# Will this change to a Trainium2 kernel pass its check?

The kernel runs 4 model parts in a row (deberta, vae, musicgen, opt350) on the 8 cores of one Trainium2 chip. It is written with Tile and Bass and kept as a source tree under src/, which a build step joins into one file. The check builds it, runs it in the instruction-level simulator with the race detector on, and compares the outputs with a reference. The source before the change passes.

## The change

~~~diff
--- a/src/common/vectors.py
+++ b/src/common/vectors.py
@@ -18,8 +18,9 @@
         if any(e[4] < P for e in self.entries):
             nc.vector.memset(rows[:n_rows, :], 0.0)
         for key, source, skip, n, width, columns in self.entries:
-            src = kit.ins[source][:].flatten()[skip : skip + n * width].rearrange("(n w) -> n w", w=width)
-            for c in columns:
+            pieces = [(source, skip, c) for c in columns] if isinstance(source, str) else source
+            for name, start, c in pieces:
+                src = kit.ins[name][:].flatten()[start : start + n * width].rearrange("(n w) -> n w", w=width)
                 engine.dma_start(out=rows[self.at[key] : self.at[key] + n, c : c + width], in_=src)
         ps = kit.bank(bank, [P, P], BF16, "vec")
         nc.tensor.transpose(ps[:, :n_rows], rows[:n_rows, :], kit.ident[:n_rows, :n_rows])
--- a/src/deberta/attention.py
+++ b/src/deberta/attention.py
@@ -6,10 +6,11 @@
 CHUNKS = ((0, 512), (512, 512), (1024, 256))
 UNITS = [(h, m) for m in range(5) for h in (0, 1)] + [(2, m) for m in range(5)]
 N = len(UNITS)
+PAIRS = [tuple(range(u, min(u + 2, N))) for u in range(0, N, 2)]
 SPLIT = 3
 KINDS = ("s", "cm", "exp", "rc", "nrm", "t0", "t1", "e0", "e1", "pv", "oev")
-def ends(u):
-    return UNITS[u][0] > 0
+def puts(pair):
+    return 1 if UNITS[pair[0]][0] == 0 else len(pair)
 class Pipeline:
     def __init__(self, kit):
         self.kit, self.ev = kit, Events(kit, "da", KINDS)
@@ -18,19 +19,23 @@
         self.high = kit.bank(7, [128, KB - SPLIT, 128], BF16, "high")
         self.neg = [kit.sb("d_neg", copy=i) for i in range(2)]
         self.prob = [kit.sb("d_P", copy=i) for i in range(3)]
-        self.turned = [kit.sb("d_PT", copy=i) for i in range(2)]
+        self.turned = [kit.sb("d_PT", copy=i) for i in range(4)]
         self.st = [kit.sb("d_st", copy=i) for i in range(4)]
         self.send = kit.state["d_send"]
         self.t0 = self.low[:].bitcast(BF16)[:, 0 : 128 * SPLIT].rearrange("p (b c) -> p b c", c=128)
         self.o = self.low[:, 256:384]
     def scores(self, u):
         kit, ev, (h, m) = self.kit, self.ev, UNITS[u]
-        QT, KTt, T = (kit.state[n] for n in ("d_QT", "d_KT", "d_T"))
-        t, rows, ps = h // 2, slice(64 * (h % 2), 64 * (h % 2) + 64), self.score[u % 2]
+        QT, swapped, KTt, T = (kit.state[n] for n in ("d_QT", "d_QT2", "d_KT", "d_T"))
+        ps, queries, t = self.score[u % 2], slice(128 * m, 128 * m + 128), h // 2
+        near = slice(64 * (h % 2), 64 * (h % 2) + 64)
+        far = slice(64 - near.start, 128 - near.start)
         ev.wait(kit.nc.tensor, "cm", u - 1)
-        q, j = QT[rows, t, 128 * m : 128 * m + 128], 1024 - 256 * m
-        for c0, n in CHUNKS:
+        for c, (c0, n) in enumerate(CHUNKS):
+            rows = far if c == 1 else near
+            q = swapped[rows, queries] if c == 1 and h < 2 else QT[rows, t, queries]
             kit.nc.tensor.matmul(ps[:, c0 : c0 + n], q, KTt[rows, t, c0 : c0 + n], start=True, stop=False)
+        j = 1024 - 256 * m
         for c0, n in CHUNKS:
             last = kit.nc.tensor.matmul(ps[:, c0 : c0 + n], kit.anti[:], T[:, h, j + c0 : j + c0 + n], start=False, stop=True)
         ev.mark("s", last)
@@ -42,15 +47,17 @@
             last = kit.nc.tensor.transpose(out, self.prob[u % 3][:, 128 * b : 128 * b + 128], kit.ident[:])
             if b in (SPLIT - 1, KB - 1):
                 ev.mark("t0" if b < SPLIT else "t1", last)
-    def mix(self, u):
-        kit, ev, h = self.kit, self.ev, UNITS[u][0]
-        for kind, n in (("e0", u + 1), ("e1", u + 1), ("oev", sum(ends(i) for i in range(u)))):
+    def mix(self, p):
+        kit, ev, pair = self.kit, self.ev, PAIRS[p]
+        for kind, n in (("e0", pair[-1] + 1), ("e1", pair[-1] + 1), ("oev", sum(map(puts, PAIRS[:p])))):
             ev.wait(kit.nc.tensor, kind, n)
-        out = self.o[64 * (h % 2) : 64 * (h % 2) + 64]
         for b in range(KB):
-            last = kit.nc.tensor.matmul(
-                out, kit.state["d_V"][:, b, 64 * h : 64 * h + 64], self.turned[u % 2][:, b, :], start=b == 0, stop=b == KB - 1
-            )
+            for side, u in enumerate(pair):
+                h = UNITS[u][0]
+                last = kit.nc.tensor.matmul(
+                    self.o[64 * side : 64 * side + 64], kit.state["d_V"][:, b, 64 * h : 64 * h + 64], self.turned[u % 4][:, b, :],
+                    start=b == 0, stop=b == KB - 1,
+                )
         ev.mark("pv", last)
     def keep_warm(self, n):
         for _ in range(n):
@@ -69,17 +76,21 @@
     def move_low(self, u):
         v, ev = self.kit.nc.vector, self.ev
         ev.wait(v, "t0", u + 1)
-        ev.mark("e0", v.tensor_copy(self.turned[u % 2][:, 0:SPLIT, :], self.t0))
-    def put(self, u):
-        v, ev, (h, m) = self.kit.nc.vector, self.ev, UNITS[u]
-        ev.wait(v, "pv", u + 1)
-        t, rows = h // 2, slice(0, 128 if h < 2 else 64)
-        bias = VECS.column(self.kit, "v01" if h < 2 else "v2")
-        if m == 0:
-            out, n = self.send[rows, :, t, 64:80], 16
-        else:
-            out, n = self.send[rows, 2 * m - 2 : 2 * m, t, 0:64], 64
-        ev.mark("oev", v.tensor_scalar_add(out, self.o[rows].rearrange("p (s c) -> p s c", c=n), bias[rows, :]))
+        ev.mark("e0", v.tensor_copy(self.turned[u % 4][:, 0:SPLIT, :], self.t0))
+    def put(self, p):
+        v, ev, pair = self.kit.nc.vector, self.ev, PAIRS[p]
+        ev.wait(v, "pv", p + 1)
+        both = puts(pair) == 1 and len(pair) == 2
+        for side, u in enumerate(pair[:1] if both else pair):
+            h, m = UNITS[u]
+            rows = slice(0, 128) if both else slice(64 * side, 64 * side + 64)
+            to = rows if both else slice(0, 64)
+            bias = VECS.column(self.kit, "v01" if both else "v2")
+            if m == 0:
+                out, n = self.send[to, :, h // 2, 64:80], 16
+            else:
+                out, n = self.send[to, 2 * m - 2 : 2 * m, h // 2, 0:64], 64
+            ev.mark("oev", v.tensor_scalar_add(out, self.o[rows].rearrange("p (s c) -> p s c", c=n), bias[rows, :]))
     def exp(self, u):
         a, ev, st = self.kit.nc.scalar, self.ev, self.st[u % 4]
         ev.wait(a, "cm", u + 1)
@@ -87,23 +98,27 @@
     def move_high(self, u):
         a, ev = self.kit.nc.scalar, self.ev
         ev.wait(a, "t1", u + 1)
-        ev.mark("e1", a.copy(self.turned[u % 2][:, SPLIT:, :], self.high[:]))
+        ev.mark("e1", a.copy(self.turned[u % 4][:, SPLIT:, :], self.high[:]))
     def run(self):
         at = lambda u: 0 <= u < N
+        ending = {pair[-1]: p for p, pair in enumerate(PAIRS)}
         self.scores(0)
         for k in range(N + 3):
-            for f, u in ((self.mix, k - 3), (self.turn, k - 2), (self.scores, k + 1)):
+            p = ending.get(k - 3)
+            if p is not None:
+                self.mix(p)
+            for f, u in ((self.turn, k - 2), (self.scores, k + 1)):
                 at(u) and f(u)
             for f, u in ((self.divide, k - 2), (self.move_scores, k), (self.move_low, k - 2)):
                 at(u) and f(u)
-            at(k - 3) and ends(k - 3) and self.put(k - 3)
-            if k == N + 2:
-                self.keep_warm(26)
+            if p is not None:
+                self.put(p)
             for f, u in ((self.exp, k - 1), (self.move_high, k - 2)):
                 at(u) and f(u)
+        self.keep_warm(26)
     def tiles(self):
         st = self.kit.state
-        inputs = [st["d_QT"], st["d_KT"], st["d_T"], st["d_V"], self.kit.anti, self.kit.ident]
+        inputs = [st["d_QT"], st["d_QT2"], st["d_KT"], st["d_T"], st["d_V"], self.kit.anti, self.kit.ident]
         return {
             "pv": [*inputs, *self.turned, *self.prob], "cm": self.score, "e0": self.turned, "e1": [self.high, *self.turned],
             "exp": [*self.neg, *self.st, *self.prob], "nrm": [*self.prob, *self.st], "rc": self.st,
--- a/src/deberta/load.py
+++ b/src/deberta/load.py
@@ -4,12 +4,8 @@
 from src.deberta.config import H, KB, T_COLS
 from src.deberta.plan import VECS
 def weights(kit, engine, name, buf):
-    w = kit.sb(buf)
-    src = kit.ins[name][:, :].rearrange("(k p) n -> p k n", p=128)
-    engine.dma_start(out=w[:, :, 0:192], in_=src)
-    if w.shape[2] > 192:
-        engine.dma_start(out=w[:, :, 192:256], in_=src[:, :, 128:192])
-    kit.state[buf] = w
+    w = kit.state[buf] = kit.sb(buf)
+    engine.dma_start(out=w[:], in_=kit.ins[name][:, :].rearrange("(p k) n -> p k n", k=6))
 def run(kit):
     nc, ins = kit.nc, kit.ins
     x = ins["deberta_x"]
--- a/src/deberta/plan.py
+++ b/src/deberta/plan.py
@@ -5,6 +5,7 @@
 VECS = Pack("d_vecs", "d_load", "d_out", [
     ("q01", "deberta_b_q", 0, 1, 128, (0,)), ("q2", "deberta_b_q", 128, 1, 64, (0, 64)),
     ("k01", "deberta_b_k", 0, 1, 128, (0,)), ("k2", "deberta_b_k", 128, 1, 64, (0, 64)),
+    ("k10", (("deberta_b_k", 64, 0), ("deberta_b_k", 0, 64)), 0, 1, 64, ()),
     ("v01", "deberta_b_v", 0, 1, 128, (0,)), ("v2", "deberta_b_v", 128, 1, 64, (0, 64)),
     whole("o", "deberta_b_o", KT), whole("g_a", "deberta_g_a", KT), whole("b_a", "deberta_b_a", KT),
     whole("up", "deberta_b_up", FT), whole("down", "deberta_b_down", KT), whole("g_m", "deberta_g_m", KT), whole("b_m", "deberta_b_m", KT),
@@ -13,8 +14,10 @@
     return VECS.bufs() + [
         Buf("d_xn", (D,), BF16, "d_load", "d_qkv", copies=KB),
         Buf("d_xT", (KT, S), BF16, "d_load", "d_qkv"),
-        Buf("d_wq", (KT, 256), BF16, "d_load", "d_qkv"),
-        Buf("d_wk", (KT, 256), BF16, "d_load", "d_qkv"),
+        Buf("d_wq", (KT, 192), BF16, "d_load", "d_qkv"),
+        Buf("d_wk", (KT, 192), BF16, "d_load", "d_qkv"),
+        Buf("d_w2", (KT, 128), BF16, "d_load", "d_qkv", copies=2),
+        Buf("d_QT2", (640,), BF16, "d_qkv", "d_attn"),
         Buf("d_wv", (KT, 192), BF16, "d_load", "d_qkv"),
         Buf("d_T", (H, T_COLS), BF16, "d_load", "d_attn"),
         Buf("d_xo", (2, D), BF16, "d_load", "d_attn"),
@@ -24,7 +27,7 @@
         Buf("d_V", (KB, 192), BF16, "d_qkv", "d_attn"),
         Buf("d_P", (S,), BF16, "d_attn", "d_attn", copies=3),
         Buf("d_neg", (S,), F32, "d_attn", "d_attn", copies=2),
-        Buf("d_PT", (KB, 128), BF16, "d_attn", "d_attn", copies=2),
+        Buf("d_PT", (KB, 128), BF16, "d_attn", "d_attn", copies=4),
         Buf("d_st", (4,), F32, "d_attn", "d_attn", copies=4),
         Buf("d_send", (8, 2, 80), BF16, "d_attn", "d_mix"),
         Buf("d_recv", (8, 2, 80), BF16, "d_attn", "d_mix"),
--- a/src/deberta/qkv.py
+++ b/src/deberta/qkv.py
@@ -1,48 +1,86 @@
+from concourse import mybir
 from src.common.kit import ALU, BF16, ds
 from src.common.matmul import accumulate
-from src.deberta.config import KB, KT, S
+from src.deberta.config import D, KB, KT
 from src.deberta.plan import VECS
-def transpose_x(kit):
-    nc = kit.nc
-    xT = kit.sb("d_xT")
-    for b in range(KB):
-        ps = kit.bank(b % 4, [128, KT, 128], BF16, "xT")
+class Projections:
+    def __init__(self, kit):
+        self.kit, self.nc, st = kit, kit.nc, kit.state
+        self.wq, self.wk, self.wv = st["d_wq"], st["d_wk"], st["d_wv"]
+        self.xT, self.QT, self.QT2, self.KT, self.V = (kit.sb(n) for n in ("d_xT", "d_QT", "d_QT2", "d_KT", "d_V"))
+        st.update(d_QT=self.QT, d_QT2=self.QT2, d_KT=self.KT, d_V=self.V)
+        self.turns = 0
+    def pairs_of_heads(self):
+        self.wk10, self.wq22 = (self.kit.sb("d_w2", copy=i) for i in range(2))
+        for at, src in ((0, 64), (64, 0)):
+            self.nc.gpsimd.tensor_copy(self.wk10[:, :, at : at + 64], self.wk[:, :, src : src + 64])
+            self.nc.gpsimd.tensor_copy(self.wq22[:, :, at : at + 64], self.wq[:, :, 128:192])
+    def turn(self, blocks):
+        for b in blocks:
+            ps = self.kit.bank(self.turns % 2, [128, KT, 128], BF16, "xT")
+            for k in range(KT):
+                self.nc.tensor.transpose(ps[:, k, :], self.kit.state["d_xn"][b][:, k:D:KT], self.kit.ident[:])
+            copy = self.nc.scalar.copy if b % 2 else self.nc.vector.tensor_copy
+            copy(self.xT[:, :, 128 * b : 128 * b + 128], ps[:])
+            self.turns += 1
+    def keys(self, c0, n, w, bias, bank):
+        ps = self.kit.bank(bank, [128, n], name="k")
+        accumulate(self.nc, ps[:], ((w[:, k, 0:128], self.xT[:, k, c0 : c0 + n]) for k in range(KT)))
+        self.nc.scalar.add(self.KT[:, 0, c0 : c0 + n], ps[:], VECS.column(self.kit, bias))
+    def keys_third(self, bank):
+        w = self.wk[:, :, 128:192]
+        ps = [self.kit.bank(bank + i, [128, 512], name="k2") for i in range(2)]
         for k in range(KT):
-            nc.tensor.transpose(ps[:, k, :], kit.state["d_xn"][b][:, 128 * k : 128 * k + 128], kit.ident[:])
-        copy = nc.scalar.copy if b % 2 else nc.vector.tensor_copy
-        copy(xT[:, :, 128 * b : 128 * b + 128], ps[:])
-    kit.state["d_xT"] = xT
+            for i in range(2):
+                out = ps[i][64 * i : 64 * i + 64, :]
+                self.nc.tensor.matmul(out, w[:, k, :], self.xT[:, k, 512 * i : 512 * i + 512], start=k == 0, stop=k == KT - 1)
+        bias = VECS.column(self.kit, "k2")
+        for i in range(2):
+            rows = slice(64 * i, 64 * i + 64)
+            self.nc.scalar.add(self.KT[rows, 1, 512 * i : 512 * i + 512], ps[i][rows, :], bias[rows, :])
+        ps = self.kit.bank(bank, [128, 256], name="k2")
+        accumulate(self.nc, ps[0:64, :], ((w[:, k, :], self.xT[:, k, 1024:1280]) for k in range(KT)))
+        self.nc.scalar.add(self.KT[0:64, 1, 1024:1280], ps[0:64, :], bias[0:64, :])
+    def queries(self, t, w, bias, banks):
+        halves = self.xT[:].rearrange("p k (b two c) -> p k b two c", two=2, c=64)
+        hf = self.kit.pid("tensor") // 4
+        for bank, (b0, nb) in zip(banks, ((0, 2), (2, 8))):
+            ps = self.kit.bank(bank, [128, nb, 64], name="q")
+            rhs = halves[:, :, b0 : b0 + nb, ds(hf, 1), :]
+            accumulate(self.nc, ps[:], ((w[:, k, 0:128], rhs[:, k, :, 0, :]) for k in range(KT)))
+            out = self.QT[:, t, 64 * b0 : 64 * (b0 + nb)].rearrange("p (b c) -> p b c", c=64)
+            self.nc.vector.tensor_scalar(out, ps[:], VECS.column(self.kit, bias), 0.125, ALU.add, ALU.mult)
+    def swap(self):
+        for to, src in ((0, 64), (64, 0)):
+            self.nc.vector.tensor_copy(self.QT2[to : to + 64, :], self.QT[src : src + 64, 0, :])
+    def values(self, blocks):
+        for b in blocks:
+            ps = self.kit.bank(4 + b % 2, [128, 192], name="v")
+            accumulate(self.nc, ps[:], ((self.xT[:, k, 128 * b : 128 * b + 128], self.wv[:, k, :]) for k in range(KT)))
+            (self.nc.scalar.copy if b % 2 else self.nc.vector.tensor_copy)(self.V[:, b, :], ps[:])
 def own_rows_T(kit):
     nc, xo = kit.nc, kit.state["d_xo"]
-    xoT = kit.sb("d_xoT")
+    xoT = kit.state["d_xoT"] = kit.sb("d_xoT")
     for hf in range(2):
-        ps = kit.bank(4 + hf, [128, KT, 80], BF16, "xoT")
+        ps = kit.bank(hf, [128, KT, 80], BF16, "xoT")
         for k in range(KT):
             nc.tensor.transpose(ps[:, k, :], xo[0:80, hf, 128 * k : 128 * k + 128], kit.ident[0:80, 0:80])
         nc.vector.tensor_copy(xoT[:, :, 80 * hf : 80 * hf + 80], ps[:])
-    kit.state["d_xoT"] = xoT
 def run(kit):
-    nc = kit.nc
-    transpose_x(kit)
-    xT, wq, wk, wv = (kit.state[n] for n in ("d_xT", "d_wq", "d_wk", "d_wv"))
-    QT, KTt, V = kit.sb("d_QT"), kit.sb("d_KT"), kit.sb("d_V")
-    hf = kit.pid("tensor") // 4
-    halves = xT[:].rearrange("p k (b two c) -> p k b two c", two=2, c=64)
-    for t, (kq, kk) in enumerate((("q01", "k01"), ("q2", "k2"))):
-        for i, (c0, n) in enumerate(((0, 512), (512, 512), (1024, 256))):
-            ps = kit.bank(4 + (3 * t + i) % 4, [128, n], name="k")
-            accumulate(nc, ps[:], ((wk[:, k, 128 * t : 128 * t + 128], xT[:, k, c0 : c0 + n]) for k in range(KT)))
-            nc.scalar.add(KTt[:, t, c0 : c0 + n], ps[:], VECS.column(kit, kk))
-        for i, (b0, nb) in enumerate(((0, 2), (2, 8))):
-            ps = kit.bank(i, [128, nb, 64], name="q")
-            rhs = halves[:, :, b0 : b0 + nb, ds(hf, 1), :]
-            accumulate(nc, ps[:], ((wq[:, k, 128 * t : 128 * t + 128], rhs[:, k, :, 0, :]) for k in range(KT)))
-            out = QT[:, t, 64 * b0 : 64 * (b0 + nb)].rearrange("p (b c) -> p b c", c=64)
-            nc.vector.tensor_scalar(out, ps[:], VECS.column(kit, kq), 0.125, ALU.add, ALU.mult)
-    for b in range(KB):
-        ps = kit.bank(2 + b % 2, [128, 192], name="v")
-        accumulate(nc, ps[:], ((xT[:, k, 128 * b : 128 * b + 128], wv[:, k, :]) for k in range(KT)))
-        nc.vector.tensor_copy(V[:, b, :], ps[:])
-    own_rows_T(kit)
-    kit.state.update(d_QT=QT, d_KT=KTt, d_V=V)
+    p = Projections(kit)
+    p.pairs_of_heads()
+    with kit.tc.manual_schedule(engines={mybir.EngineType.PE}):
+        p.turn(range(0, 4))
+        p.keys(0, 512, p.wk, "k01", 2)
+        p.turn(range(4, 8))
+        p.keys(512, 512, p.wk10, "k10", 3)
+        p.values(range(0, 4))
+        p.turn(range(8, 10))
+        p.keys(1024, 256, p.wk, "k01", 2)
+        p.queries(0, p.wq, "q01", (6, 7))
+        p.swap()
+        p.values(range(4, 10))
+        p.queries(1, p.wq22, "q2", (6, 7))
+        p.keys_third(2)
+        own_rows_T(kit)
 
~~~

## Review

The diff rewrites the pairing of heads in src/deberta/attention.py, doubles the d_PT copies and moves mix and put to pairs. Which waits order the score, turned, prob and low tiles in the old file?

~~~text
$ cat -n src/deberta/attention.py | sed -n '1,80p'
1	from src.common import exchange
2	from src.common.events import Events
3	from src.common.kit import ACT, ALU, BF16, F32
4	from src.deberta.config import KB, S
5	from src.deberta.plan import VECS
6	CHUNKS = ((0, 512), (512, 512), (1024, 256))
7	UNITS = [(h, m) for m in range(5) for h in (0, 1)] + [(2, m) for m in range(5)]
8	N = len(UNITS)
9	SPLIT = 3
10	KINDS = ("s", "cm", "exp", "rc", "nrm", "t0", "t1", "e0", "e1", "pv", "oev")
11	def ends(u):
12	    return UNITS[u][0] > 0
13	class Pipeline:
14	    def __init__(self, kit):
15	        self.kit, self.ev = kit, Events(kit, "da", KINDS)
16	        self.score = [kit.bank(3 * i, [128, S], name="s") for i in range(2)]
17	        self.low = kit.bank(6, [128, 512], F32, "low")
18	        self.high = kit.bank(7, [128, KB - SPLIT, 128], BF16, "high")
19	        self.neg = [kit.sb("d_neg", copy=i) for i in range(2)]
20	        self.prob = [kit.sb("d_P", copy=i) for i in range(3)]
21	        self.turned = [kit.sb("d_PT", copy=i) for i in range(2)]
22	        self.st = [kit.sb("d_st", copy=i) for i in range(4)]
23	        self.send = kit.state["d_send"]
24	        self.t0 = self.low[:].bitcast(BF16)[:, 0 : 128 * SPLIT].rearrange("p (b c) -> p b c", c=128)
25	        self.o = self.low[:, 256:384]
26	    def scores(self, u):
27	        kit, ev, (h, m) = self.kit, self.ev, UNITS[u]
28	        QT, KTt, T = (kit.state[n] for n in ("d_QT", "d_KT", "d_T"))
29	        t, rows, ps = h // 2, slice(64 * (h % 2), 64 * (h % 2) + 64), self.score[u % 2]
30	        ev.wait(kit.nc.tensor, "cm", u - 1)
31	        q, j = QT[rows, t, 128 * m : 128 * m + 128], 1024 - 256 * m
32	        for c0, n in CHUNKS:
33	            kit.nc.tensor.matmul(ps[:, c0 : c0 + n], q, KTt[rows, t, c0 : c0 + n], start=True, stop=False)
34	        for c0, n in CHUNKS:
35	            last = kit.nc.tensor.matmul(ps[:, c0 : c0 + n], kit.anti[:], T[:, h, j + c0 : j + c0 + n], start=False, stop=True)
36	        ev.mark("s", last)
37	    def turn(self, u):
38	        kit, ev = self.kit, self.ev
39	        ev.wait(kit.nc.tensor, "nrm", u + 1)
40	        for b in range(KB):
41	            out = self.t0[:, b] if b < SPLIT else self.high[:, b - SPLIT]
42	            last = kit.nc.tensor.transpose(out, self.prob[u % 3][:, 128 * b : 128 * b + 128], kit.ident[:])
43	            if b in (SPLIT - 1, KB - 1):
44	                ev.mark("t0" if b < SPLIT else "t1", last)
45	    def mix(self, u):
46	        kit, ev, h = self.kit, self.ev, UNITS[u][0]
47	        for kind, n in (("e0", u + 1), ("e1", u + 1), ("oev", sum(ends(i) for i in range(u)))):
48	            ev.wait(kit.nc.tensor, kind, n)
49	        out = self.o[64 * (h % 2) : 64 * (h % 2) + 64]
50	        for b in range(KB):
51	            last = kit.nc.tensor.matmul(
52	                out, kit.state["d_V"][:, b, 64 * h : 64 * h + 64], self.turned[u % 2][:, b, :], start=b == 0, stop=b == KB - 1
53	            )
54	        ev.mark("pv", last)
55	    def keep_warm(self, n):
56	        for _ in range(n):
57	            self.kit.nc.tensor.matmul(self.score[0][:, 0:512], self.kit.ones[:], self.kit.filler[:], start=True, stop=True)
58	    def divide(self, u):
59	        v, ev, st, prob = self.kit.nc.vector, self.ev, self.st[u % 4], self.prob[u % 3]
60	        ev.wait(v, "exp", u + 1)
61	        ev.mark("rc", v.reciprocal(st[:, 2:3], st[:, 1:2]))
62	        ev.wait(v, "rc", u + 1)
63	        ev.mark("nrm", v.tensor_scalar_mul(prob[:], prob[:], st[:, 2:3]))
64	    def move_scores(self, u):
65	        v, ev = self.kit.nc.vector, self.ev
66	        ev.wait(v, "s", u + 1)
67	        low = self.st[u % 4][:, 0:1]
68	        ev.mark("cm", v.tensor_scalar(self.neg[u % 2][:], self.score[u % 2][:], -1.0, 3.0e38, ALU.mult, ALU.min, accum_out=low))
69	    def move_low(self, u):
70	        v, ev = self.kit.nc.vector, self.ev
71	        ev.wait(v, "t0", u + 1)
72	        ev.mark("e0", v.tensor_copy(self.turned[u % 2][:, 0:SPLIT, :], self.t0))
73	    def put(self, u):
74	        v, ev, (h, m) = self.kit.nc.vector, self.ev, UNITS[u]
75	        ev.wait(v, "pv", u + 1)
76	        t, rows = h // 2, slice(0, 128 if h < 2 else 64)
77	        bias = VECS.column(self.kit, "v01" if h < 2 else "v2")
78	        if m == 0:
79	            out, n = self.send[rows, :, t, 64:80], 16
80	        else:
~~~

Lines 37-54 showed turn waits on "nrm" alone and mix is where the tensor queue waits on "e0" and "e1"; the diff runs one mix per pair, 8 in place of 15. High is one bank, so a turn may overwrite it before move_high has read it. Do exp, move_high and the loop order close that?

~~~text
$ cat -n src/deberta/attention.py | sed -n '80,140p'
80	        else:
81	            out, n = self.send[rows, 2 * m - 2 : 2 * m, t, 0:64], 64
82	        ev.mark("oev", v.tensor_scalar_add(out, self.o[rows].rearrange("p (s c) -> p s c", c=n), bias[rows, :]))
83	    def exp(self, u):
84	        a, ev, st = self.kit.nc.scalar, self.ev, self.st[u % 4]
85	        ev.wait(a, "cm", u + 1)
86	        ev.mark("exp", a.activation(self.prob[u % 3][:], self.neg[u % 2][:], ACT.Exp, bias=st[:, 0:1], scale=-1.0, accum_out=st[:, 1:2]))
87	    def move_high(self, u):
88	        a, ev = self.kit.nc.scalar, self.ev
89	        ev.wait(a, "t1", u + 1)
90	        ev.mark("e1", a.copy(self.turned[u % 2][:, SPLIT:, :], self.high[:]))
91	    def run(self):
92	        at = lambda u: 0 <= u < N
93	        self.scores(0)
94	        for k in range(N + 3):
95	            for f, u in ((self.mix, k - 3), (self.turn, k - 2), (self.scores, k + 1)):
96	                at(u) and f(u)
97	            for f, u in ((self.divide, k - 2), (self.move_scores, k), (self.move_low, k - 2)):
98	                at(u) and f(u)
99	            at(k - 3) and ends(k - 3) and self.put(k - 3)
100	            if k == N + 2:
101	                self.keep_warm(26)
102	            for f, u in ((self.exp, k - 1), (self.move_high, k - 2)):
103	                at(u) and f(u)
104	    def tiles(self):
105	        st = self.kit.state
106	        inputs = [st["d_QT"], st["d_KT"], st["d_T"], st["d_V"], self.kit.anti, self.kit.ident]
107	        return {
108	            "pv": [*inputs, *self.turned, *self.prob], "cm": self.score, "e0": self.turned, "e1": [self.high, *self.turned],
109	            "exp": [*self.neg, *self.st, *self.prob], "nrm": [*self.prob, *self.st], "rc": self.st,
110	            "oev": [self.low, self.send, st["d_vecs"]],
111	        }
112	def run(kit):
113	    kit.state["d_send"] = kit.sb("d_send")
114	    kit.nc.vector.memset(kit.state["d_send"][64:128, :, 1, :], 0.0)
115	    p, done = Pipeline(kit), {}
116	    with kit.tc.tile_critical(name="d_attention", done=done):
117	        p.run()
118	        p.ev.close(done, p.tiles())
119	    recv = kit.state["d_recv"] = kit.sb("d_recv")
120	    exchange.scatter(kit, recv[:], p.send[:], "R p S t c -> S p R t c")
~~~

The waits and marks in src/deberta/attention.py go through Events, imported on line 2 from src.common.events. Hazards named so far: high overwritten early, turned reused, prob reused, the o columns overwritten. What does Events count, and does a wait or a mark bring any order beyond its own kind?

~~~text
$ cat -n src/common/events.py | sed -n '1,60p'
1	class Events:
2	    def __init__(self, kit, prefix, kinds):
3	        self.sems = {k: kit.tc.alloc_semaphore(f"{prefix}_{k}") for k in kinds}
4	        self.count = dict.fromkeys(kinds, 0)
5	    def mark(self, kind, inst):
6	        inst.then_inc(self.sems[kind], 1)
7	        self.count[kind] += 1
8	        return inst
9	    def wait(self, engine, kind, n):
10	        if n > 0:
11	            engine.wait_ge(self.sems[kind], n)
12	    def close(self, done, tiles):
13	        for kind, sem in self.sems.items():
14	            done[(sem, self.count[kind])] = list(tiles.get(kind, ()))
~~~

Line 102 puts exp(k-1) ahead of move_high(k-2), and Events adds no wait beyond the one for the awaited kind. For odd u, turn(u) thus follows "nrm" of u, which can precede "e1" of u-1. Would the race detector report such a pair in PSUM from missing order alone, or only from overlapping times?

~~~text
$ grep -rnE '[Rr]ace.?[Dd]etect|detect_race|vector.?clock|happens.before' lib/concourse
(library or docs, not printed)
~~~

The overwrite of high is pending the detector's rule. The diff also loads the weights with rows split as (p k), while xT is built by stride. Which weights go through this loader in src/deberta/load.py?

~~~text
$ cat -n src/deberta/load.py | sed -n '1,50p'
1	import concourse.bass as bass
2	from src.common.kit import ds
3	from src.common.stream import Load, tiles
4	from src.deberta.config import H, KB, T_COLS
5	from src.deberta.plan import VECS
6	def weights(kit, engine, name, buf):
7	    w = kit.sb(buf)
8	    src = kit.ins[name][:, :].rearrange("(k p) n -> p k n", p=128)
9	    engine.dma_start(out=w[:, :, 0:192], in_=src)
10	    if w.shape[2] > 192:
11	        engine.dma_start(out=w[:, :, 192:256], in_=src[:, :, 128:192])
12	    kit.state[buf] = w
13	def run(kit):
14	    nc, ins = kit.nc, kit.ins
15	    x = ins["deberta_x"]
16	    xn = []
17	    for b in range(KB):
18	        t = kit.sb("d_xn", copy=b)
19	        (nc.sync if b % 2 == 0 else nc.scalar).dma_start(out=t[:], in_=x[128 * b : 128 * b + 128, :])
20	        xn.append(t)
21	    kit.state["d_xn"] = xn
22	    weights(kit, nc.sync, "deberta_w_k", "d_wk")
23	    weights(kit, nc.scalar, "deberta_w_q", "d_wq")
24	    weights(kit, nc.scalar, "deberta_w_v", "d_wv")
25	    VECS.load(kit, nc.gpsimd, 7)
26	    skew(kit)
27	    own_rows(kit)
28	def skew(kit):
29	    nc, pb = kit.nc, kit.ins["deberta_pos_bias"]
30	    T = kit.sb("d_T")
31	    hf = kit.pid("sync") // 4
32	    for h in range(H):
33	        for part, base in ((0, 64), (64, 128)):
34	            row = pb[h, :]
35	            src = bass.AP(row.tensor, row.offset + (part + base) - hf * 64, [[1, 64], [1, T_COLS]])
36	            nc.sync.dma_start(out=T[part : part + 64, h, :], in_=src)
37	    kit.state["d_T"] = T
38	def own_rows(kit):
39	    nc, x = kit.nc, kit.ins["deberta_x"]
40	    xo = kit.sb("d_xo")
41	    c = kit.pid("sync")
42	    small = (c // 4) * 128 + (c % 4) * 16
43	    for hf in range(2):
44	        nc.sync.dma_start(out=xo[0:64, hf, :], in_=x[ds(c * 128 + (256 + 64 * hf), 64), :])
45	        nc.sync.dma_start(out=xo[64:80, hf, :], in_=x[ds(small + 64 * hf, 16), :])
46	    kit.state["d_xo"] = xo
47	def wo_parts(ins):
48	    src = ins["deberta_w_o"][:, :].rearrange("(g r) n -> r g n", g=4)
49	    return [((slice(0, 128), slice(None), 0), src[0:128]), ((slice(0, 64), slice(None), 1), src[128:192])]
50	LOADS = [Load("d_wo", wo_parts), tiles("d_up", "deberta_w_up", 1), tiles("d_down", "deberta_w_down", 6)]
~~~

The diff adds d_w2 and d_QT2, two more d_PT copies and one more entry to the bias pack in src/deberta/plan.py. Which lifetimes and sizes stand around them?

~~~text
$ cat -n src/deberta/plan.py | sed -n '1,60p'
1	from src.common.arena import Buf
2	from src.common.kit import BF16, F32
3	from src.common.vectors import Pack, whole
4	from src.deberta.config import COLS, D, FF, FT, H, KB, KT, S, T_COLS
5	VECS = Pack("d_vecs", "d_load", "d_out", [
6	    ("q01", "deberta_b_q", 0, 1, 128, (0,)), ("q2", "deberta_b_q", 128, 1, 64, (0, 64)),
7	    ("k01", "deberta_b_k", 0, 1, 128, (0,)), ("k2", "deberta_b_k", 128, 1, 64, (0, 64)),
8	    ("v01", "deberta_b_v", 0, 1, 128, (0,)), ("v2", "deberta_b_v", 128, 1, 64, (0, 64)),
9	    whole("o", "deberta_b_o", KT), whole("g_a", "deberta_g_a", KT), whole("b_a", "deberta_b_a", KT),
10	    whole("up", "deberta_b_up", FT), whole("down", "deberta_b_down", KT), whole("g_m", "deberta_g_m", KT), whole("b_m", "deberta_b_m", KT),
11	])
12	def bufs():
13	    return VECS.bufs() + [
14	        Buf("d_xn", (D,), BF16, "d_load", "d_qkv", copies=KB),
15	        Buf("d_xT", (KT, S), BF16, "d_load", "d_qkv"),
16	        Buf("d_wq", (KT, 256), BF16, "d_load", "d_qkv"),
17	        Buf("d_wk", (KT, 256), BF16, "d_load", "d_qkv"),
18	        Buf("d_wv", (KT, 192), BF16, "d_load", "d_qkv"),
19	        Buf("d_T", (H, T_COLS), BF16, "d_load", "d_attn"),
20	        Buf("d_xo", (2, D), BF16, "d_load", "d_attn"),
21	        Buf("d_xoT", (KT, COLS), BF16, "d_load", "d_mix"),
22	        Buf("d_QT", (2, 640), BF16, "d_qkv", "d_attn"),
23	        Buf("d_KT", (2, S), BF16, "d_qkv", "d_attn"),
24	        Buf("d_V", (KB, 192), BF16, "d_qkv", "d_attn"),
25	        Buf("d_P", (S,), BF16, "d_attn", "d_attn", copies=3),
26	        Buf("d_neg", (S,), F32, "d_attn", "d_attn", copies=2),
27	        Buf("d_PT", (KB, 128), BF16, "d_attn", "d_attn", copies=2),
28	        Buf("d_st", (4,), F32, "d_attn", "d_attn", copies=4),
29	        Buf("d_send", (8, 2, 80), BF16, "d_attn", "d_mix"),
30	        Buf("d_recv", (8, 2, 80), BF16, "d_attn", "d_mix"),
31	        Buf("d_wo", (4, 2, D), BF16, "d_load", "d_mix"),
32	        Buf("d_up", (KT, FF), BF16, "d_load", "d_ffn"),
33	        Buf("d_down", (FT, D), BF16, "d_load", "d_ffn"),
34	        Buf("d_v", (KT, COLS), F32, "d_mix", "d_out"),
35	        Buf("d_vb", (KT, COLS), BF16, "d_mix", "d_out"),
36	        Buf("d_sq", (KT, COLS), BF16, "d_mix", "d_out"),
37	        Buf("d_mean", (COLS,), F32, "d_mix", "d_out"),
38	        Buf("d_rstd", (COLS,), F32, "d_mix", "d_out"),
39	        Buf("d_x1", (KT, COLS), BF16, "d_mix", "d_out"),
40	        Buf("d_hid", (FT, COLS), BF16, "d_ffn", "d_ffn"),
41	        Buf("d_yT", (KT, COLS), BF16, "d_ffn", "m_self"),
42	        Buf("d_yn", (D,), BF16, "v_c1", "end"),
43	        Buf("d_ys", (2, D), BF16, "v_c1", "end"),
44	        Buf("d_land", (8, D), BF16, "v_c1", "end"),
45	        Buf("d_tiny", (2, D), BF16, "v_c1", "end"),
46	    ]
~~~

The diff lets an entry of the pack name several pieces, and gives k10 an empty columns tuple. How does src/common/vectors.py count rows, lay the entries out and name their source?

~~~text
$ cat -n src/common/vectors.py | sed -n '1,45p'
1	from src.common.arena import Buf
2	from src.common.kit import BF16, F32, P
3	def whole(key, source, rows):
4	    return (key, source, 0, rows, P, (0,))
5	class Pack:
6	    def __init__(self, name, first, last, entries):
7	        self.name, self.first, self.last, self.entries = name, first, last, entries
8	        self.at, self.rows = {}, 0
9	        for key, _, _, n, _, _ in entries:
10	            self.at[key] = self.rows
11	            self.rows += n
12	        assert self.rows <= P, self.rows
13	    def bufs(self):
14	        return [Buf(self.name + "_rows", (P,), BF16, self.first, self.last), Buf(self.name, (P,), F32, self.first, self.last)]
15	    def load(self, kit, engine, bank):
16	        nc, n_rows = kit.nc, self.rows
17	        rows = kit.sb(self.name + "_rows")
18	        if any(e[4] < P for e in self.entries):
19	            nc.vector.memset(rows[:n_rows, :], 0.0)
20	        for key, source, skip, n, width, columns in self.entries:
21	            src = kit.ins[source][:].flatten()[skip : skip + n * width].rearrange("(n w) -> n w", w=width)
22	            for c in columns:
23	                engine.dma_start(out=rows[self.at[key] : self.at[key] + n, c : c + width], in_=src)
24	        ps = kit.bank(bank, [P, P], BF16, "vec")
25	        nc.tensor.transpose(ps[:, :n_rows], rows[:n_rows, :], kit.ident[:n_rows, :n_rows])
26	        cols = kit.sb(self.name)
27	        nc.vector.tensor_copy(cols[:, :n_rows], ps[:, :n_rows])
28	        kit.state[self.name] = cols
29	    def column(self, kit, key, i=0):
30	        r = self.at[key] + i
31	        return kit.state[self.name][:, r : r + 1]
32	    def span(self, kit, key, n):
33	        r = self.at[key]
34	        return kit.state[self.name][:, r : r + n]
~~~

The grep pointed to lib/concourse/race_detector.pyi lines 2 to 241 and named a sender's clock, without showing yet whether times matter. load.py lines 22-24 send w_k, w_q, w_v through weights; wo_parts stands apart. Vectors lines 9-11 count rows, so k10 adds one. What do the detector's lines say it tests?

~~~text
$ cat -n lib/concourse/race_detector.pyi | sed -n '110,180p'
(library or docs, not printed)
~~~

In plan.py lines 16-27 the changed sizes are 256 to 192 columns for two weights, and two more copies of (KB, 128). Where does src/common place these buffers, and what limit applies?

~~~text
$ grep -rnE 'class |def |assert|raise|LIMIT|BYTES|PHASES|"d_attn"' src/common/arena.py
5:LIMIT = 207 * 1024
8:class Buf:
16:    def bytes(self):
21:def _first_fit(bufs, at):
25:        assert lo <= hi, b.name
35:def plan(bufs, stages):
40:    assert top <= LIMIT, f"SBUF plan needs {top} bytes of {LIMIT}"
44:class Arena:
45:    def __init__(self, tc, sb_pool, ps_pool, table):
48:    def sb(self, name, copy=0, shape=None, dtype=None):
50:        assert copy < b.copies
55:    def bank(self, first, shape, dtype=F32, name="ps"):
58:def pools(tc):
~~~

The diff puts the tensor work of the projections under manual_schedule, while attention runs in a tile_critical. Does Tile define manual_schedule with an engines argument?

~~~text
$ grep -rnE 'def manual_schedule|def tile_critical|manual_schedule\(|in_critical|race detector' lib/concourse/tile.py
(nothing)
~~~

The detector's lines name an engine's clock and what the completion of a DMA proves; the test is likely of order rather than elapsed time. The tile.py grep printed nothing, so manual_schedule stays open. The arena grep gave LIMIT on line 5 and its assert on line 40. How does arena.py place buffers, and does bank add any guard between two accesses?

~~~text
$ cat -n src/common/arena.py | sed -n '1,66p'
1	from dataclasses import dataclass
2	from concourse import mybir
3	import concourse.bass as bass
4	from src.common.kit import F32, P
5	LIMIT = 207 * 1024
6	ALIGN = 64
7	@dataclass
8	class Buf:
9	    name: str
10	    shape: tuple
11	    dtype: object
12	    first: str
13	    last: str
14	    copies: int = 1
15	    offset: int = -1
16	    def bytes(self):
17	        n = mybir.dt.size(self.dtype)
18	        for d in self.shape:
19	            n *= d
20	        return -(-n // ALIGN) * ALIGN
21	def _first_fit(bufs, at):
22	    placed, offsets = [], {}
23	    for b in bufs:
24	        lo, hi, need = at[b.first], at[b.last], b.bytes() * b.copies
25	        assert lo <= hi, b.name
26	        busy = sorted((offsets[o.name], offsets[o.name] + o.bytes() * o.copies) for o in placed if at[o.first] <= hi and at[o.last] >= lo)
27	        off = 0
28	        for s, e in busy:
29	            if off + need <= s:
30	                break
31	            off = max(off, e)
32	        offsets[b.name] = off
33	        placed.append(b)
34	    return max(offsets[b.name] + b.bytes() * b.copies for b in bufs), offsets
35	def plan(bufs, stages):
36	    at = {s: i for i, s in enumerate(stages)}
37	    size, span = (lambda b: b.bytes() * b.copies), (lambda b: at[b.last] - at[b.first])
38	    keys = [lambda b: (-size(b), at[b.first]), lambda b: (-span(b), -size(b)), lambda b: -size(b) * (1 + span(b)), lambda b: (at[b.first], -size(b))]
39	    top, offsets = min((_first_fit(sorted(bufs, key=k), at) for k in keys), key=lambda r: r[0])
40	    assert top <= LIMIT, f"SBUF plan needs {top} bytes of {LIMIT}"
41	    for b in bufs:
42	        b.offset = offsets[b.name]
43	    return {b.name: b for b in bufs}
44	class Arena:
45	    def __init__(self, tc, sb_pool, ps_pool, table):
46	        self.tc, self.sb_pool, self.ps_pool, self.table = tc, sb_pool, ps_pool, table
47	        self.count = 0
48	    def sb(self, name, copy=0, shape=None, dtype=None):
49	        b = self.table[name]
50	        assert copy < b.copies
51	        self.count += 1
52	        return self.sb_pool.tile(
53	            [P, *(shape or b.shape)], dtype or b.dtype, name=f"{name}_{self.count}", offset=b.offset + copy * b.bytes()
54	        )
55	    def bank(self, first, shape, dtype=F32, name="ps"):
56	        self.count += 1
57	        return self.ps_pool.tile(list(shape), dtype, name=f"{name}_{self.count}", offset=first * 2048)
58	def pools(tc):
59	    return (
60	        tc.tile_pool(name="sb", bufs=1),
61	        tc.tile_pool(name="ps", bufs=1, space=bass.MemoryType.PSUM),
62	    )
~~~

Still undecided are the SBUF total, the rule by which accesses to one PSUM bank are called a race, and manual_schedule. What do the pages under docs say of races between engines and of tile_critical and manual_schedule?

~~~text
$ grep -rnE '[Rr]ace|manual_schedule|tile_critical' docs
(library or docs, not printed)
~~~

Arena lines 21-43 place buffers by first fit over stages and stop above 207 * 1024 bytes; bank only gives a fixed offset. The docs grep pointed to a Tile page that was not opened, so the detector's rule and manual_schedule stay open. What does the check say of the unguarded overwrite of high?

## Verdict

1. The change runs mix once per pair. Old line 95 put mix(u-1) ahead of turn(u), and mix waited for "e1" >= u (line 47). That ordered turn(u)'s writes to high, the single tile of bank 7 (line 18), after move_high(u-1) had read it.
2. In the changed loop, k=3 has no pair ending at unit 0, so no mix runs. turn(1) waits for "nrm" >= 2 alone (line 39). "nrm" 2 comes from divide(1), which follows "exp" 2. At k=2 the scalar queue issues exp(1) before move_high(0) (line 102), so "exp" 2 proves nothing of that read. The waits of scores are on "cm", also before it. Events adds no other order. Every odd u repeats this.
3. The low tile is closed: move_low(u-1) precedes divide(u) on vector, and turn(u) waits for "nrm".
4. The four turned copies are closed: put of the earlier pair waits for "pv" on vector before move_low reuses a copy, and "t1" comes after that mix on the tensor queue. The o columns keep the "oev" wait. prob is closed by move_high(u-3)'s "t1" wait ahead of exp(u).
5. Weights and xT both use row 6p+k; k10 and the swapped heads match.
6. Open: the SBUF total (arena line 40), manual_schedule's order, and the detector's rule, likely order rather than time. These weigh less than step 2, so the tensor write to high likely races with the scalar read.

Forecast: data race.

## The check

~~~text
tile_stack_deberta_vae_musicgen_opt350.py: 40 modules, 1485 lines
E   concourse.bass_interp.WorkerRaceCondition: Worker process crashed during simulation: 1 (exit code 1), 2 (exit code 1), 3 (exit code 1), 4 (exit code 1), 5 (exit code 1), 6 (exit code 1), 7 (exit code 1), 8 (exit code 1)
E   Worker 1 raised bass_rust.PsumBankConflict: PSUM bank conflict (core 0): PE WRITE(high_97_584) and the earlier Activation READ(high_97_584) both use PSUM bank 7, partitions 0-31, and nothing orders them: the earlier instruction is Activation instruction #27 and engine PE is only synchronized with Activation instructions through #26. Two engines may not access one 2048-byte PSUM bank within the same 32-partition quadrant at the same time, reads included and whether or not their bytes overlap (here partitions 0-127 on Activation and 0-127 on PE): the bank is one single-ported RAM per partition and the hardware does not arbitrate. On trn2 the NEFF runs to completion and NRT reports TRAINIUM_NC_ERROR_TYPE_PSUM_COLLISION (NRT_EXEC_COMPLETED_WITH_ERR, code 1004), a colliding read can return corrupted data and a colliding Activation or DVE write is mostly dropped; measured for every pairing of a PE write, an Activation read or write and a DVE read or write in one block, clean across quadrants and across banks. Order the two with a semaphore wait, or put them on different banks. (neuron-
E   Prior Instruction I-654 : ACT TensorCopy wait:S[DVE_88]>=30 out=[dt.bfloat16@d_PT_103_590_set+384:[[1280, 128], [1, 896]]] in=[dt.bfloat16@high_97_584_set:[[896, 128], [1, 896]]]  update:S[da_e1]++1 layer=timed_kernel
E   Current Instruction I-659 :  PE Matmult out=[dt.bfloat16@high_97_584_set:[[896, 128], [1, 128]]] in=[dt.bfloat16@c_ident_1_100_set:[[128, 128], [1, 128]], dt.bfloat16@d_P_101_588_set+384:[[1280, 128], [1, 128]]] start_tensor_calc=True stop_tensor_calc=True is_transpose=True tile_size=(128, 128) tile_position=(0, 0)  layer=timed_kernel
E   Prior READ AP: PhysicalAccessPattern(ap=[[896, 128], [1, 896]], offset=0, dtype=dt.bfloat16, dynamic_ap_info=None, memref='high_97_584', memsetref='high_97_584_set', shape_register=None, bass_ap=None)
E   Current WRITE AP: PhysicalAccessPattern(ap=[[896, 128], [1, 128]], offset=0, dtype=dt.bfloat16, dynamic_ap_info=None, memref='high_97_584', memsetref='high_97_584_set', shape_register=None, bass_ap=None)
E   Prior Instruction Traceback:
E     File "test_sim_stack_deberta_vae_musicgen_opt350.py", line 1161, in test_tile_stack_deberta_vae_musicgen_opt350
E       _rtest()
E     File "test_sim_stack_deberta_vae_musicgen_opt350.py", line 867, in test_tile_stack_deberta_vae_musicgen_opt350
E       _ret = tile_stack_deberta_vae_musicgen_opt350_kernel(tc, ins, outs)
E     File "src/main.py:6, in tile_stack_deberta_vae_musicgen_opt350_kernel
E       schedule__run(common_kit__Kit(tc, ins, outs))
E     File "src/schedule.py:21, in schedule__run
E       deberta_layer__run(kit, lambda: schedule__constants(kit))
E     File "src/deberta/layer.py:8, in deberta_layer__run
E       deberta_attention__run(kit)
E     File "src/deberta/attention.py:132, in deberta_attention__run
E       p.run()
E     File "src/deberta/attention.py:117, in run
E       at(u) and f(u)
E     File "src/deberta/attention.py:101, in move_high
E       ev.mark("e1", a.copy(self.turned[u % 4][:, deberta_attention__SPLIT:, :], self.high[:]))
E   Current Instruction Traceback:
E     File "test_sim_stack_deberta_vae_musicgen_opt350.py", line 1161, in test_tile_stack_deberta_vae_musicgen_opt350
E       _rtest()
E     File "test_sim_stack_deberta_vae_musicgen_opt350.py", line 867, in test_tile_stack_deberta_vae_musicgen_opt350
E       _ret = tile_stack_deberta_vae_musicgen_opt350_kernel(tc, ins, outs)
E     File "src/main.py:6, in tile_stack_deberta_vae_musicgen_opt350_kernel
E       schedule__run(common_kit__Kit(tc, ins, outs))
E     File "src/schedule.py:21, in schedule__run
E       deberta_layer__run(kit, lambda: schedule__constants(kit))
E     File "src/deberta/layer.py:8, in deberta_layer__run
E       deberta_attention__run(kit)
E     File "src/deberta/attention.py:132, in deberta_attention__run
E       p.run()
E     File "src/deberta/attention.py:111, in run
E       at(u) and f(u)
E     File "src/deberta/attention.py:47, in turn
E       last = kit.nc.tensor.transpose(out, self.prob[u % 3][:, 128 * b : 128 * b + 128], kit.ident[:])
E   (The other workers' errors are in this exception's `raised`, and on stderr.)
1 failed
~~~

## Finding the cause

The check answered the question on high: it reports a bank 7 conflict between a tensor write and the earlier scalar read in move_high, with nothing ordering them. Does a wait for "e1" in turn cure it?

PsumBankConflict names the transpose in turn writing high in bank 7 and the scalar copy in move_high reading it. High is a single tile. Before the change, mix(u-1) ran ahead of turn(u) and waited for "e1" to reach u, so move_high(u-1) had finished. The changed run calls mix only when k-3 ends a pair. For odd u, k-3 is u-1, the first unit of a pair, and mix is skipped. turn(u) then waits only for "nrm" u+1, which follows "exp" u+1; the scalar queue issues exp(u) before move_high(u-1), so the last read of high is not covered. The call of mix through ending.get(k - 3) in the changed run set it off. The tensor queue needs its own wait for "e1" >= u.

~~~diff
--- a/src/deberta/attention.py
+++ b/src/deberta/attention.py
@@ -42,6 +42,7 @@
     def turn(self, u):
         kit, ev = self.kit, self.ev
         ev.wait(kit.nc.tensor, "nrm", u + 1)
+        ev.wait(kit.nc.tensor, "e1", u)
         for b in range(KB):
             out = self.t0[:, b] if b < SPLIT else self.high[:, b - SPLIT]
             last = kit.nc.tensor.transpose(out, self.prob[u % 3][:, 128 * b : 128 * b + 128], kit.ident[:])
~~~

The bank 7 conflict should go away: move_high(u-1) does not depend on turn(u), so the wait closes no cycle, and mixing by pairs stays. The run likely passes; the code in src/deberta/qkv.py has built, and its values were not yet compared.

~~~text
tile_stack_deberta_vae_musicgen_opt350.py: 40 modules, 1486 lines
Relative error of output 0 in the simulator: 3.255e-03
Relative error of output 1 in the simulator: 3.977e-03
Relative error of output 2 in the simulator: 4.698e-03
Relative error of output 3 in the simulator: 1.023e-02
1 passed
~~~

## Why

In src/deberta/attention.py, the tile high in PSUM bank 7 is written by turn on the tensor queue and read by move_high on the scalar queue. Before the change, mix(u-1) ran ahead of turn(u) and waited for "e1" to reach u. With one mix per pair, none runs between turn(u-1) and turn(u) for odd u. The "nrm" wait in turn(u) follows exp(u), which the scalar queue issues before move_high(u-1), so it does not cover that read. The first run raised PsumBankConflict on these two accesses. With a wait for "e1" >= u added in turn, and nothing else altered, the kernel passed.

In these runs, turn's overwrite of high held when the tensor queue had first waited for the previous unit's "e1", in mix or in turn, and failed where that wait was missing.

Read before the verdict: src/deberta/attention.py:1-80, src/deberta/attention.py:80-140, src/common/events.py:1-60, src/deberta/load.py:1-50, src/deberta/plan.py:1-60, src/common/vectors.py:1-45, lib/concourse/race_detector.pyi:110-180, src/common/arena.py:1-66.
